# Will this change to a Trainium2 kernel pass its check?

The kernel runs 3 model parts in a row (persimmon, moonl, qwen317) on the 8 cores of one Trainium2 chip. It is written with Tile and Bass and kept as a source tree under src/, which a build step joins into one file. The check builds it, runs it in the instruction-level simulator with the race detector on, and compares the outputs with a reference. The source before the change passes.

## The change

~~~diff
--- a/src/schedule.py
+++ b/src/schedule.py
@@ -19,16 +19,19 @@
 from src.qwen317 import plan as q_plan
 from src.qwen317 import prepare as q_prepare
 from src.qwen317 import project as q_project
-def persimmon_projections(job):
+def numbered(m, name, numbers):
+    return [getattr(m, f"{name}{i}") for i in numbers]
+def sender(job):
+    return lambda tile: getattr(job.mem, f"send{tile % 3}")
+def persimmon_opening(job):
     with job.section():
         projected, job.own_rows = p_opening.projections(job, p_plan.VECTORS + m_plan.VECTORS + q_plan.VECTORS)
         m_plan.load_projections(job, [projected])
-def persimmon_block(job):
-    m, x = job.mem, job.exchange
-    received = [getattr(m, f"recv{i}") for i in range(6)]
+def persimmon_attention_up(job):
+    m, x = job.mem, job.exchange
+    received = numbered(m, "recv", range(6))
     with x.block([*(r[:] for r in received), m.gathered0[:], m.gathered1[:]], sends=8):
-        attention = p_attention.begin(job)
-        steps = attention.tiles(range(6), lambda t: getattr(m, f"send{t % 3}"))
+        steps = p_attention.begin(job).tiles(range(6), sender(job))
         for t in range(6):
             with job.section():
                 _, rows, copies = next(steps)
@@ -38,8 +41,7 @@
                 with job.section():
                     p_middle.norm_rows(job, 0, job.own_rows[0])
                 x.gather(m.gathered0[:], m.flipped0[:])
-        for _ in steps:
-            raise AssertionError("attention has steps left")
+        assert next(steps, None) is None
         up = p_mlp.Up(job)
         with job.section():
             up.blocks(0, range(0, 4))
@@ -52,104 +54,128 @@
             m_plan.load_gate_up(job, [raised])
             m_plan.load_attention(job, [raised])
             m_attention.silence_copy(job)
+    job.up_ready = up.ready
+def enter_moonl(job, half):
+    m = job.mem
+    rows = getattr(m, f"rows{half}")
+    with job.section():
+        ready = p_tail.rows_out(job, half, m.ring(6, 7))[-1:]
+        job.tail_marks[half] = ready
+        own_x = rows[: m_config.rows(half), : m_config.WIDTH]
+        own, flipped = m_enter.norm_flip(job, half, own_x, "moonl_g_a", (m.banks[4], m.banks[5]), ready)
+        job.result([own], flipped)
+    job.exchange.gather(getattr(m, f"tokens{half}")[:], own[:])
+    return own, flipped
+def latent_moonl(job, half, own, flipped):
+    m = job.mem
+    with job.section():
+        job.touch(own)
+        lat, mark = m_enter.latent(job, half, own, flipped, m.banks[6], m.banks[7])
+        job.result([lat], [mark])
+    job.exchange.gather(getattr(m, f"latent{half}")[:], lat[:])
+def persimmon_down_moonl_entry(job):
+    m, x = job.mem, job.exchange
+    received = numbered(m, "recv", range(6))
+    gathers = [m.tokens0, m.tokens1, m.latent0, m.latent1]
+    job.tail_marks, job.normed2_read, job.latn_read = [None, None], None, None
+    with x.block([*(r[:] for r in received), *(g[:] for g in gathers)], sends=10):
+        banks = m.ring(0, 1, 2, 3)
+        for t in range(6):
+            rows = sender(job)(t)
+            with job.section():
+                copies, lowered = p_mlp.down(job, t, rows, banks, (job.up_ready, *job.wdn_marks))
+                job.result([rows], copies)
+            x.scatter(received[t][:], rows[:])
+            if t == 3:
+                entered = enter_moonl(job, 0)
+            if t == 4:
+                latent_moonl(job, 0, *entered)
+        projection = m_project.Projection(job)
+        with job.section():
+            m_plan.load_down(job, [lowered])
+            q_plan.load_keys(job, [lowered])
+            m_project.turn_tables(job, m.banks[4], [lowered])
+            job.result([m.tokens0], [projection.queries(0)])
+        entered = enter_moonl(job, 1)
+        with job.section():
+            job.result([m.latent0], projection.keys_values(0))
+        latent_moonl(job, 1, *entered)
+    return projection
+def moonl_attention(job, projection):
+    m, x = job.mem, job.exchange
+    received = numbered(m, "recv", range(5))
+    narrow = lambda t: t[:, : m_config.WIDTH]
+    attention = m_attention.begin(job, projection.marks)
+    with x.block([r[:] for r in received[:3]], sends=3):
+        steps = attention.tiles(m_config.HALVES[0], sender(job))
+        for t in m_config.HALVES[0]:
+            with job.section():
+                _, rows, copies = next(steps)
+                job.result([rows], copies)
+            x.scatter(narrow(received[t]), narrow(rows))
+        assert next(steps, None) is None
+    with job.section():
+        read = projection.queries(1)
+        full, moved = projection.keys_values(1)
+        job.result([m.tokens1, m.latent1], [read, full, moved])
+        q_plan.load_weights(job, [full])
+        q_plan.load_small(job, [full])
+        q_prepare.tables(job)
     y0 = [job.nc.dram_tensor(f"y0_rows{half}", [8, 48, 2048], BF16) for half in range(2)]
-    with x.block([*(r[:] for r in received), *(y[:, :, :] for y in y0)], sends=8):
-        banks, job.tail_marks = m.ring(0, 1, 2, 3), []
-        for t in range(6):
-            rows = getattr(m, f"send{t % 3}")
-            with job.section():
-                copies, lowered = p_mlp.down(job, t, rows, banks, (up.ready, *job.wdn_marks))
-                job.result([rows], copies)
-            x.scatter(received[t][:], rows[:])
-            if t in (4, 5):
-                half = t - 4
+    buffers = [*(r[:] for r in received[3:]), m.tokens0[:], m.tokens1[:], *(y[:, :, :] for y in y0)]
+    with x.block(buffers, sends=6):
+        steps = attention.tiles(m_config.HALVES[1], sender(job))
+        for t in m_config.HALVES[1]:
+            with job.section():
+                _, rows, copies = next(steps)
+                job.result([rows], copies)
+            x.scatter(narrow(received[t]), narrow(rows))
+            if t == 3:
                 with job.section():
-                    job.tail_marks.append(p_tail.rows_out(job, half, m.ring(6, 7))[-1:])
-                    if half:
-                        m_plan.load_down(job, [lowered])
-                        q_plan.load_keys(job, [lowered])
-                        q_plan.load_small(job, [lowered])
-                        m_project.turn_tables(job, m.banks[4], [lowered])
-                        q_prepare.tables(job)
-                        job.key_marks = [None] * 8
-                        q_prepare.flip_keys(job, range(16), m.ring(4, 5))
-                x.gather_rows(y0[half][:, :, :], getattr(m, f"rows{half}")[:])
-    for half in range(2):
-        p_tail.store(job, half, y0[half])
-def moonl_block(job):
-    m, x = job.mem, job.exchange
-    tokens, latents = [m.tokens0, m.tokens1], [m.latent0, m.latent1]
-    job.normed2_read = job.latn_read = None
-    flips = (m.banks[4], m.banks[5])
-    with x.block([t[:] for t in tokens + latents], sends=4):
+                    own = m_middle.norm_rows(job, 0, m.ring(7, 4), (m.banks[4], m.banks[5]))
+                x.gather(m.tokens0[:], own[:])
+        assert next(steps, None) is None
+        with job.section():
+            own = m_middle.norm_rows(job, 1, m.ring(7, 4), (m.banks[4], m.banks[5]))
+        x.gather(m.tokens1[:], own[:])
+        with job.section():
+            q_prepare.clear(job, [attention.read])
+            job.key_marks = [None] * 8
+            q_prepare.flip_keys(job, range(16), m.ring(0, 1, 2, 3))
+        gate_up = m_mlp.GateUp(job)
+        job.act.preload_act_table_set("silu_and_others")
         for half in range(2):
-            rows = getattr(m, f"rows{half}")[: m_config.rows(half), : m_config.WIDTH]
-            with job.section():
-                own, flipped = m_enter.norm_flip(job, half, rows, "moonl_g_a", flips, job.tail_marks[half])
-                job.touch(getattr(m, f"rows{half}"))
-                job.result([own], flipped)
-            x.gather(tokens[half][:], own[:])
-            with job.section():
-                job.touch(own)
-                lat, mark = m_enter.latent(job, half, own, flipped, m.banks[6], m.banks[7])
-                job.result([lat], [mark])
-            x.gather(latents[half][:], lat[:])
-        with job.section():
-            projection = m_project.Projection(job)
-            for half in range(2):
-                read = projection.queries(half)
-                full, moved = projection.keys_values(half)
-                job.result([tokens[half], latents[half]], [read, full, moved])
-            job.projected = full
-    received = [getattr(m, f"recv{i}") for i in range(6)]
-    with x.block([*(r[:] for r in received[:5]), *(t[:] for t in tokens)], sends=7):
-        attention = m_attention.begin(job, projection.marks)
-        steps = attention.tiles(range(5), lambda t: getattr(m, f"send{t % 3}"))
-        for t in range(5):
-            with job.section():
-                if t == 0:
-                    q_plan.load_weights(job, [job.projected])
-                _, rows, copies = next(steps)
-                job.result([rows], copies)
-            x.scatter(received[t][:, : m_config.WIDTH], rows[:, : m_config.WIDTH])
-            if t >= 3:
-                with job.section():
-                    own = m_middle.norm_rows(job, t - 3, m.ring(7, 4), flips)
-                x.gather(tokens[t - 3][:], own[:])
-        for _ in steps:
-            raise AssertionError("attention has steps left")
-        job.act.preload_act_table_set("silu_and_others")
-        gate_up = m_mlp.GateUp(job)
-        for half in range(2):
-            with job.section():
-                if half == 0:
-                    q_prepare.clear(job, [attention.read])
+            with job.section():
                 full = gate_up.blocks(half, range(m_config.HIDDEN_BLOCKS))
-                job.result([tokens[half]], [full])
-        job.gated = full
+                job.result([getattr(m, f"tokens{half}")], [full])
+            x.gather_rows(y0[half][:, :, :], getattr(m, f"rows{half}")[:])
+    with job.section():
+        q_plan.load_values(job, [full])
+    return gate_up, y0
+def moonl_down(job, gate_up):
+    m, x = job.mem, job.exchange
+    received = numbered(m, "recv", range(6))
+    narrow = lambda t: t[:, : m_config.WIDTH]
     y1 = [job.nc.dram_tensor(f"y1_rows{half}", [8, m_config.rows(half), m_config.WIDTH], BF16) for half in range(2)]
-    outs = [*(r[:] for r in received[:5]), received[5][:, : m_config.WIDTH], *(y[:, :, :] for y in y1)]
-    with x.block(outs, sends=8):
+    buffers = [*(r[:] for r in received[:5]), narrow(received[5]), *(y[:, :, :] for y in y1)]
+    with x.block(buffers, sends=8):
         banks = m.ring(0, 1, 2, 3)
         for t in (3, 4, 0, 1, 2):
-            rows = getattr(m, f"send{t % 3}")
-            with job.section():
-                if t == 3:
-                    q_plan.load_values(job, [job.gated])
+            rows = sender(job)(t)
+            with job.section():
                 copies, _ = m_mlp.down(job, t, rows, banks, gate_up.ready)
                 job.result([rows], copies)
-            x.scatter(received[t][:, : m_config.WIDTH], rows[:, : m_config.WIDTH])
-            if t in (4, 2):
-                half = 1 if t == 4 else 0
+            x.scatter(narrow(received[t]), narrow(rows))
+            if t in (1, 2):
+                half = 1 if t == 1 else 0
                 own = getattr(m, f"rows{half}")
                 with job.section():
                     m_tail.rows_out(job, half, m.ring(6, 7))
                 if half:
-                    x.stack_rows(received[5][:, : m_config.WIDTH], own[16:32, : m_config.WIDTH])
+                    x.stack_rows(narrow(received[5]), own[16:32, : m_config.WIDTH])
                 x.gather_rows(y1[half][:, :, :], own[: m_config.rows(half), : m_config.WIDTH])
-    for half in range(2):
-        m_tail.store(job, half, y1[half])
-def qwen317_block(job):
+    return y1
+def qwen317(job):
     m, x = job.mem, job.exchange
     banks, flip_bank = m.ring(0, 1, 2, 3), m.banks[4]
     with x.block([m.recv0[:]], sends=1):
@@ -172,8 +198,14 @@
     m_plan.place(job.mem)
     q_plan.place(job.mem)
     with job.tc.manual_schedule():
-        persimmon_projections(job)
-        persimmon_block(job)
-        moonl_block(job)
-        qwen317_block(job)
+        persimmon_opening(job)
+        persimmon_attention_up(job)
+        projection = persimmon_down_moonl_entry(job)
+        gate_up, y0 = moonl_attention(job, projection)
+        y1 = moonl_down(job, gate_up)
+        for half in range(2):
+            p_tail.store(job, half, y0[half])
+        qwen317(job)
+        for half in range(2):
+            m_tail.store(job, half, y1[half])
 
~~~

## Review

The change splits the block functions of src/schedule.py into new exchange blocks and moves the flips, tables and loads between them. The first question is what the unchanged src/schedule.py states, including block boundaries and the order of its sections.

~~~text
$ cat -n src/schedule.py | sed -n '1,80p'
1	from src.common.arena import BF16
2	from src.moonl import attention as m_attention
3	from src.moonl import config as m_config
4	from src.moonl import enter as m_enter
5	from src.moonl import middle as m_middle
6	from src.moonl import mlp as m_mlp
7	from src.moonl import plan as m_plan
8	from src.moonl import project as m_project
9	from src.moonl import tail as m_tail
10	from src.persimmon import attention as p_attention
11	from src.persimmon import middle as p_middle
12	from src.persimmon import mlp as p_mlp
13	from src.persimmon import opening as p_opening
14	from src.persimmon import plan as p_plan
15	from src.persimmon import tail as p_tail
16	from src.qwen317 import attend as q_attend
17	from src.qwen317 import enter as q_enter
18	from src.qwen317 import finish as q_finish
19	from src.qwen317 import plan as q_plan
20	from src.qwen317 import prepare as q_prepare
21	from src.qwen317 import project as q_project
22	def persimmon_projections(job):
23	    with job.section():
24	        projected, job.own_rows = p_opening.projections(job, p_plan.VECTORS + m_plan.VECTORS + q_plan.VECTORS)
25	        m_plan.load_projections(job, [projected])
26	def persimmon_block(job):
27	    m, x = job.mem, job.exchange
28	    received = [getattr(m, f"recv{i}") for i in range(6)]
29	    with x.block([*(r[:] for r in received), m.gathered0[:], m.gathered1[:]], sends=8):
30	        attention = p_attention.begin(job)
31	        steps = attention.tiles(range(6), lambda t: getattr(m, f"send{t % 3}"))
32	        for t in range(6):
33	            with job.section():
34	                _, rows, copies = next(steps)
35	                job.result([rows], copies)
36	            x.scatter(received[t][:], rows[:])
37	            if t == 4:
38	                with job.section():
39	                    p_middle.norm_rows(job, 0, job.own_rows[0])
40	                x.gather(m.gathered0[:], m.flipped0[:])
41	        for _ in steps:
42	            raise AssertionError("attention has steps left")
43	        up = p_mlp.Up(job)
44	        with job.section():
45	            up.blocks(0, range(0, 4))
46	            p_middle.norm_rows(job, 1, job.own_rows[1])
47	        x.gather(m.gathered1[:], m.flipped1[:])
48	        with job.section():
49	            up.blocks(0, range(4, 8))
50	        with job.section():
51	            raised = up.blocks(1, range(8))
52	            m_plan.load_gate_up(job, [raised])
53	            m_plan.load_attention(job, [raised])
54	            m_attention.silence_copy(job)
55	    y0 = [job.nc.dram_tensor(f"y0_rows{half}", [8, 48, 2048], BF16) for half in range(2)]
56	    with x.block([*(r[:] for r in received), *(y[:, :, :] for y in y0)], sends=8):
57	        banks, job.tail_marks = m.ring(0, 1, 2, 3), []
58	        for t in range(6):
59	            rows = getattr(m, f"send{t % 3}")
60	            with job.section():
61	                copies, lowered = p_mlp.down(job, t, rows, banks, (up.ready, *job.wdn_marks))
62	                job.result([rows], copies)
63	            x.scatter(received[t][:], rows[:])
64	            if t in (4, 5):
65	                half = t - 4
66	                with job.section():
67	                    job.tail_marks.append(p_tail.rows_out(job, half, m.ring(6, 7))[-1:])
68	                    if half:
69	                        m_plan.load_down(job, [lowered])
70	                        q_plan.load_keys(job, [lowered])
71	                        q_plan.load_small(job, [lowered])
72	                        m_project.turn_tables(job, m.banks[4], [lowered])
73	                        q_prepare.tables(job)
74	                        job.key_marks = [None] * 8
75	                        q_prepare.flip_keys(job, range(16), m.ring(4, 5))
76	                x.gather_rows(y0[half][:, :, :], getattr(m, f"rows{half}")[:])
77	    for half in range(2):
78	        p_tail.store(job, half, y0[half])
79	def moonl_block(job):
80	    m, x = job.mem, job.exchange
~~~

The question is where the persimmon tiles, recv, send, rows and y tiles lie in memory.

~~~text
$ cat -n src/persimmon/plan.py | sed -n '1,80p'
1	import concourse.bass as bass
2	from src.common import attend
3	from src.common.arena import BF16, F32
4	EIGHT = ("core_a", "core_b", "hbm")
5	SHARDS = {
6	    **{f"persimmon_w_{n}": (None, EIGHT) for n in ("q", "k", "v", "up")},
7	    **{f"persimmon_b_{n}": (EIGHT,) for n in ("q", "k", "v", "up")},
8	    **{f"persimmon_w_{n}": (EIGHT, None) for n in ("o", "down")},
9	}
10	VECTORS = [f"persimmon_{n}" for n in ("g_m", "b_m", "b_up")]
11	def place(mem):
12	    put = mem.place
13	    put("x", (128, 6, 2048), BF16, 0, (0, 0))
14	    put("gathered0", (128, 8, 16, 48), BF16, 0, (1, 4))
15	    put("gathered1", (128, 8, 16, 48), BF16, 12288, (1, 4))
16	    put("hT", (128, 16, 768), BF16, 24576, (0, 0))
17	    for i in range(6):
18	        put(f"recv{i}", (128, 2048), BF16, 24576 + 4096 * i, (1, 11))
19	    put("wqkv", (128, 3, 16, 256), BF16, 49152, (0, 0))
20	    put("wup", (128, 16, 1024), BF16, 73728, (0, 4))
21	    put("wdn", (128, 8, 2048), BF16, 106496, (0, 6))
22	    put("wo", (128, 2, 2048), BF16, 139264, (0, 2))
23	    put("qkT", (128, 4, 768), BF16, 147456, (0, 2))
24	    put("v", (128, 6, 256), BF16, 153600, (0, 2))
25	    put("hidT", (128, 8, 6, 128), BF16, 139264, (3, 6))
26	    for i in range(2):
27	        put(f"qk{i}", (128, 8, 64), F32, 156672 + 2048 * i, (0, 0))
28	        put(f"turned{i}", (128, 8, 64), F32, 160768 + 2048 * i, (0, 0))
29	        put(f"squares{i}", (128, 8, 64), F32, 164864 + 2048 * i, (0, 0))
30	        put(f"crossed{i}", (128, 8, 32), F32, 168960 + 1024 * i, (0, 0))
31	        put(f"qkr{i}", (128, 512), BF16, 171008 + 1024 * i, (0, 0))
32	        put(f"qk_sums{i}", (128, 16), F32, 173056 + 64 * i, (0, 0))
33	    put("turn_a", (128, 6, 2, 64), F32, 173184, (0, 0))
34	    put("turn_b", (128, 6, 2, 32), F32, 176256, (0, 0))
35	    put("angles", (128, 2, 6, 16), BF16, 177792, (0, 0))
36	    put("head_gain", (128, 2, 64), F32, 183744, (0, 0))
37	    put("small_rows", (1, 896), BF16, 184256, (0, 0))
38	    put("norm_cols16", (128, 2, 16), BF16, 179968, (0, 0))
39	    put("norm_cols", (128, 2, 16), F32, 180032, (0, 0))
40	    put("qkv_bias", (128, 768), BF16, 178432, (0, 0))
41	    put("table32", (128, 560), F32, 181248, (0, 0))
42	    put("vec_rows", (128, 128), BF16, 183488, (0, 0))
43	    put("res0", (48, 2048), F32, 156672, (1, 7))
44	    put("res1", (48, 2048), F32, 164864, (1, 7))
45	    for i in range(2):
46	        put(f"relu{i}", (128, 384), F32, 151552 + 1536 * i, (3, 4))
47	    attend.place(mem, "p_", 173056, (1, 2))
48	    for i in range(3):
49	        put(f"send{i}", (128, 2048), BF16, 181248 + 4096 * i, (1, 11))
50	    put("flipped0", (128, 16, 48), BF16, 193536, (1, 4))
51	    put("flipped1", (128, 16, 48), BF16, 195072, (1, 4))
52	    put("rows0", (48, 2048), BF16, 196608, (1, 11))
53	    put("rows1", (48, 2048), BF16, 200704, (1, 11))
54	    put("table16", (128, 560), BF16, 204800, (0, 11))
55	    put("vec_cols", (128, 128), F32, 205920, (0, 11))
56	    put("bias_rows", (33, 2048), BF16, 206432, (0, 7))
57	    put("ones", (33, 128), BF16, 211776, (0, 7))
58	    put("room", (128, 32), F32, 210528, (0, 11))
59	    put("room2", (128, 32), F32, 210656, (0, 11))
60	    put("eps", (128, 2), F32, 210784, (0, 11))
61	def load_inputs(job):
62	    m, ins, load = job.mem, job.ins, job.stream.load
63	    job.touch(m.wqkv, m.angles, m.norm_cols16)
64	    x = ins["persimmon_x"]
65	    tile = lambda t: load(m.x[:, t, :], x[128 * t : 128 * t + 128, :])
66	    job.x_marks = [tile(0)]
67	    cols = [load(m.norm_cols16[:, j, :], ins[f"persimmon_{n}"].rearrange("(p k) -> p k", k=16)) for j, n in enumerate(("g_a", "b_a"))]
68	    job.x_marks += [tile(1), tile(2)]
69	    job.norm_cols_marks, job.wqkv_marks = cols, [[] for _ in range(4)]
70	    for part in range(4):
71	        for j, n in enumerate("qkv"):
72	            w = ins[f"persimmon_w_{n}"].rearrange("(p k) c -> p k c", k=16)
73	            ks = slice(4 * part, 4 * part + 4)
74	            job.wqkv_marks[part].append(load(m.wqkv[:, j, ks, :], w[:, ks, :]))
75	    job.x_marks += [tile(t) for t in range(3, 6)]
76	def load_rows(job, batch):
77	    m, ins, at = job.mem, job.ins, 0
78	    job.touch(m.small_rows, m.angles)
79	    for n in ("b_q", "b_k", "b_v", "g_qn", "g_kn"):
80	        src = ins[f"persimmon_{n}"].rearrange("(o c) -> o c", o=1)
~~~

The question is which offsets src/moonl/plan.py gives to tokens, latent and the weights, and what its loads wait for.

~~~text
$ cat -n src/moonl/plan.py | sed -n '16,95p'
16	    put = mem.place
17	    put("tokens0", (128, 8, 12, 48), BF16, 0, (5, 9))
18	    put("tokens1", (128, 8, 12, 32), BF16, 9216, (5, 9))
19	    put("latent0", (128, 8, 4, 48), BF16, 15360, (5, 7))
20	    put("latent1", (128, 8, 4, 32), BF16, 18432, (5, 7))
21	    put("v2", (128, 5, 256), BF16, 20480, (7, 8))
22	    put("krT", (128, 5, 128), BF16, 23040, (7, 8))
23	    put("wq2", (128, 12, 384), BF16, 49152, (1, 7))
24	    put("wkv", (128, 12, 448), BF16, 58368, (1, 7))
25	    put("wlift", (128, 3, 512), BF16, 69120, (1, 7))
26	    put("wgu", (128, 12, 1024), BF16, 73728, (5, 9))
27	    put("wo2", (128, 2, 1536), BF16, 98304, (5, 8))
28	    put("wdn2", (128, 4, 1536), BF16, 139264, (7, 10))
29	    put("qnT", (128, 2, 5, 128), BF16, 151552, (7, 8))
30	    put("knT", (128, 2, 5, 128), BF16, 154112, (7, 8))
31	    put("hid2T", (128, 4, 5, 128), BF16, 151552, (9, 10))
32	    put("res20", (48, 1536), F32, 156672, (8, 11))
33	    put("res21", (32, 1536), F32, 164864, (8, 11))
34	    attend.place(mem, "m_", 173056, (8, 8))
35	    put("own0", (128, 12, 48), BF16, 193536, (5, 10))
36	    put("ownlat0", (128, 4, 48), BF16, 194688, (5, 10))
37	    put("own1", (128, 12, 32), BF16, 195072, (5, 10))
38	    put("ownlat1", (128, 4, 32), BF16, 195840, (5, 10))
39	    put("normed2", (48, 1536), BF16, 130048, (7, 10))
40	    put("lat32", (48, 128), F32, 104448, (5, 7))
41	    put("latn", (48, 512), BF16, 133120, (7, 7))
42	    put("room3", (128, 8), F32, 210816, (5, 11))
43	    put("own_angles", (48, 2, 2, 32), BF16, 210848, (1, 7))
44	    put("angles2", (128, 2, 5, 32), BF16, 211104, (1, 7))
45	    put("odd_flag", (128, 1), F32, 211744, (0, 8))
46	    put("qrT", (128, 5, 128), BF16, 122880, (7, 8))
47	    put("wide_angles", (128, 5, 128), BF16, 176896, (7, 7))
48	    put("latp", (128, 3, 5, 128), BF16, 173056, (7, 7))
49	    put("qt", (128, 384), F32, 135424, (7, 7))
50	    put("qx", (128, 384), F32, 136960, (7, 7))
51	    put("qraw", (128, 384), BF16, 138496, (7, 7))
52	    for i in range(2):
53	        put(f"turn2_{i}", (128, 5, 128), F32, 124160 + 2560 * i, (7, 7))
54	        put(f"silu{i}", (128, 384), F32, 134144 + 1536 * i, (9, 9))
55	def load_projections(job, after):
56	    m, ins, load = job.mem, job.ins, job.stream.load
57	    job.touch(m.wq2, m.wkv, m.wlift, m.angles2, m.own_angles, m.odd_flag)
58	    odd = job.rank % 2
59	    by_block = lambda name: ins[f"moonl_{name}"].rearrange("(k p) c -> p k c", p=128)
60	    job.wkv_mark = load(m.wkv[:], by_block("w_kv"), after)
61	    job.wq2_marks = []
62	    for h in range(2):
63	        for first, width, at in ((0, 128, 128 * h), (128, 64, 256 + 64 * h)):
64	            src = by_block("w_q")[:, :, bass.ds(odd * 192 + (192 * h + first), width)]
65	            job.wq2_marks.append(load(m.wq2[:, :, at : at + width], src, after))
66	    job.wlift_mark = load(m.wlift[:], by_block("w_lift")[:, :, bass.ds(odd * 256, 512)], after)
67	    job.angle2_marks = []
68	    for j, n in enumerate(("cos", "sin")):
69	        src = ins[f"moonl_{n}"]
70	        job.angle2_marks.append(load(m.angles2[:, j], src.rearrange("(t p) c -> p t c", p=128)))
71	        for t in range(5):
72	            half, at = t // 3, 16 * (t % 3)
73	            own = src[bass.ds(job.rank * 16 + 128 * t, 16), :]
74	            job.angle2_marks.append(load(m.own_angles[at : at + 16, half, j, :], own))
75	    flags = job.nc.inline_tensor(np.repeat(np.array([[1.0], [0.0]], np.float32), 128, axis=1), name="odd_flags")
76	    job.flag_mark = load(m.odd_flag[:], flags[bass.ds(odd, 1), :].rearrange("o p -> p o"))
77	def load_attention(job, after):
78	    m, odd = job.mem, job.rank % 2
79	    job.touch(m.wo2)
80	    wo = job.ins["moonl_w_o"][bass.ds(odd * 128, 256), :].rearrange("(k p) c -> p k c", p=128)
81	    job.wo2_mark = job.stream.load(m.wo2[:], wo, after)
82	def load_gate_up(job, after):
83	    m, load = job.mem, job.stream.load
84	    job.touch(m.wgu)
85	    job.wgu_marks = []
86	    for j, n in enumerate(("gate", "up")):
87	        w = job.ins[f"moonl_w_{n}"].rearrange("(k p) c -> p k c", p=128)
88	        for i in range(2):
89	            ks = slice(6 * i, 6 * i + 6)
90	            job.wgu_marks.append(load(m.wgu[:, ks, 512 * j : 512 * j + 512], w[:, ks, :], after))
91	def load_down(job, after):
92	    m = job.mem
93	    job.touch(m.wdn2)
94	    w = job.ins["moonl_w_down"].rearrange("(k p) c -> p k c", p=128)
95	    job.wdn2_marks = [job.stream.load(m.wdn2[:, 2 * i : 2 * i + 2, :], w[:, 2 * i : 2 * i + 2, :], after) for i in range(2)]
~~~

The placing helpers and the bank ring have not been shown. The question is how src/common/arena.py places tiles and whether it checks overlaps between them.

~~~text
$ cat -n src/common/arena.py | sed -n '1,33p'
1	from concourse import mybir
2	from src.common.order import Ring
3	F32, BF16 = mybir.dt.float32, mybir.dt.bfloat16
4	SIZE = {F32: 4, BF16: 2}
5	BASE = 16512
6	BYTES = 212736
7	class Bank:
8	    def __init__(self, pair, half):
9	        self.pair = pair
10	        self.f32 = pair[:, 512 * half : 512 * half + 512]
11	        self.b16 = self.f32.bitcast(BF16)
12	        self.free = None
13	class Arena:
14	    def __init__(self, nc):
15	        self.nc, self.placed, self.mem = nc, [], {}
16	        self.slab = nc.alloc_sbuf_tensor("slab", [128, BYTES], mybir.dt.uint8)
17	        self.pairs = [nc.alloc_psum_tensor(f"pair{i}", [128, 1024], F32) for i in range(4)]
18	        self.banks = [Bank(self.pairs[i // 2], i % 2) for i in range(8)]
19	    def place(self, name, shape, dtype, at, phases):
20	        size = SIZE[dtype]
21	        for n in shape[1:]:
22	            size *= n
23	        assert at % 32 == 0 and at + size <= BYTES, (name, at, size)
24	        for other, lo, hi, first, last in self.placed:
25	            apart = at >= hi or lo >= at + size or phases[0] > last or first > phases[1]
26	            assert apart, f"{name} at {at}+{size} meets {other} at {lo}..{hi}"
27	        self.placed.append((name, at, at + size, *phases))
28	        self.mem[name] = self.nc.alloc_sbuf_tensor_at(name, list(shape), dtype, offset=BASE + at)
29	        return self.mem[name]
30	    def __getattr__(self, name):
31	        return self.__dict__["mem"][name]
32	    def ring(self, *numbers):
33	        return Ring(self.banks[i] for i in numbers)
~~~

src/moonl/plan.py line 39 puts normed2 at 130048 and line 41 latn at 133120, inside wdn (106496, 32768 bytes) from src/persimmon/plan.py line 21. The question is which tiles norm_flip and latent in src/moonl/enter.py write and after which waits.

~~~text
$ cat -n src/moonl/enter.py | sed -n '1,50p'
1	from concourse import mybir
2	from src.common.flip import flip_rows
3	from src.common.norms import inverse_root
4	from src.common.order import hold
5	from src.common.tables import column
6	from src.moonl.config import BLOCKS, EPS, LATENT, LATENT_BLOCKS, WIDTH, rows
7	Op, Act = mybir.AluOpType, mybir.ActivationFunctionType
8	def norm_flip(job, half, src, gain, banks, wait):
9	    m, n = job.mem, rows(half)
10	    out, normed, room = getattr(m, f"own{half}"), m.normed2[:n, :], m.room3
11	    job.touch(m.normed2, room)
12	    hold(job.act, *wait, job.normed2_read)
13	    squared = job.A.tick(job.act.activation(normed, src, Act.Square, accum_out=room[:n, 0:1]))
14	    scaled = inverse_root(job, room[:n, 1:2], room[:n, 0:1], 1.0 / WIDTH, EPS, squared)
15	    hold(job.dve, scaled)
16	    ready = job.V.tick(job.dve.tensor_scalar(normed, src, room[:n, 1:2], None, Op.mult))
17	    marks, job.normed2_read = flip_rows(job, normed, n, BLOCKS, banks, out, gain, None, (ready,))
18	    return out, marks
19	def latent(job, half, own, flipped, bank, flip_bank):
20	    m, n, pe, act, dve = job.mem, rows(half), job.pe, job.act, job.dve
21	    out, lat, room, spin = getattr(m, f"ownlat{half}"), m.latn, m.room3, m.lat32
22	    job.touch(m.wkv, lat, room, spin, m.own_angles, m.table16, m.vec_cols, bank.pair, flip_bank.pair)
23	    hold(pe, *flipped, job.wkv_mark, bank.free)
24	    for k in range(BLOCKS):
25	        last = pe.matmul(bank.f32[:n, :448], own[:, k, :], m.wkv[:, k, :], start=k == 0, stop=k == BLOCKS - 1)
26	    full = job.P.tick(last)
27	    hold(act, full, job.latn_read)
28	    squared = job.A.tick(act.activation(lat[:n, :LATENT], bank.f32[:n, :LATENT], Act.Square, accum_out=room[:n, 2:3]))
29	    scaled = inverse_root(job, room[:n, 3:4], room[:n, 2:3], 1.0 / LATENT, EPS, squared)
30	    hold(dve, scaled, *job.angle2_marks)
31	    dve.tensor_scalar(lat[:n, :LATENT], bank.f32[:n, :LATENT], room[:n, 3:4], None, Op.mult)
32	    cos, sin = m.own_angles[:n, half, 0, :], m.own_angles[:n, half, 1, :]
33	    lo, hi = bank.f32[:n, LATENT : LATENT + 32], bank.f32[:n, LATENT + 32 : LATENT + 64]
34	    for i, (a, b) in enumerate(((lo, cos), (hi, sin), (hi, cos), (lo, sin))):
35	        bank.free = job.V.tick(dve.tensor_tensor(spin[:n, 32 * i : 32 * i + 32], a, b, Op.mult))
36	    hold(dve, bank.free)
37	    for copy in range(2):
38	        at = LATENT + 64 * copy
39	        dve.tensor_tensor(lat[:n, at : at + 32], spin[:n, 0:32], spin[:n, 32:64], Op.subtract)
40	        ready = job.V.tick(dve.tensor_tensor(lat[:n, at + 32 : at + 64], spin[:n, 64:96], spin[:n, 96:128], Op.add))
41	    hold(pe, ready, flip_bank.free)
42	    for k in range(LATENT_BLOCKS + 1):
43	        piece = flip_bank.b16[:, n * k : n * k + n]
44	        last = pe.transpose(piece, lat[:n, 128 * k : 128 * k + 128], job.ident[:n, :n])
45	    job.latn_read = job.P.tick(last)
46	    hold(act, job.latn_read)
47	    for k in range(LATENT_BLOCKS):
48	        act.activation(out[:, k, :], flip_bank.b16[:, n * k : n * k + n], Act.Copy, scale=column(job, "moonl_g_c", k))
49	    flip_bank.free = job.A.tick(act.activation(out[:, 3, :], flip_bank.b16[:, 3 * n : 4 * n], Act.Copy))
50	    return out, flip_bank.free
~~~

The question is which reads of wdn remain in src/persimmon/mlp.py down for each tile.

~~~text
$ cat -n src/persimmon/mlp.py | sed -n '1,41p'
1	from concourse import mybir
2	from src.common.order import Ring, Slot, hold
3	from src.common.products import partial_sums
4	from src.persimmon.config import BLOCKS, HIDDEN_BLOCKS, WIDTH
5	Op, Act = mybir.AluOpType, mybir.ActivationFunctionType
6	class Up:
7	    def __init__(self, job):
8	        m = job.mem
9	        self.job, self.banks = job, m.ring(0, 1, 2, 3)
10	        self.relus = Ring([Slot(m.relu0), Slot(m.relu1)])
11	    def blocks(self, half, which):
12	        job, m, pe, act, dve = self.job, self.job.mem, self.job.pe, self.job.act, self.job.dve
13	        tokens = getattr(m, f"gathered{half}")
14	        job.result([tokens], [])
15	        job.touch(m.wup, m.hidT, m.vec_cols)
16	        for h in which:
17	            bank, slot = self.banks.next(), self.relus.next()
18	            job.touch(bank.pair, slot.t)
19	            hold(pe, bank.free)
20	            for k in range(BLOCKS):
21	                if k % 4 == 0:
22	                    hold(pe, job.wup_marks[k // 4])
23	                w = m.wup[:, k, 128 * h : 128 * h + 128]
24	                last = pe.matmul(bank.f32[:, :384], w, tokens[:, :, k, :], start=k == 0, stop=k == BLOCKS - 1)
25	            full = job.P.tick(last)
26	            hold(act, full, slot.free)
27	            bias = m.vec_cols[:, job.vec_first["persimmon_b_up"] + h :][:, :1]
28	            bank.free = job.A.tick(act.activation(slot.t[:], bank.f32[:, :384], Act.Relu, bias=bias))
29	            hold(dve, bank.free)
30	            out = m.hidT[:, h, 3 * half : 3 * half + 3, :].rearrange("p t (r i) -> p r t i", i=16)
31	            src = slot.t[:].rearrange("p (r t i) -> p r t i", r=8, t=3)
32	            slot.free = job.V.tick(dve.tensor_tensor(out, src, src, Op.mult))
33	        self.ready = slot.free
34	        job.results.append(full)
35	        return full
36	def down(job, tile, out, banks, wait):
37	    m = job.mem
38	    job.touch(m.hidT, m.wdn)
39	    rows = lambda k: m.hidT[:, k, tile, :]
40	    weights = lambda k, cut: m.wdn[:, k, cut]
41	    return partial_sums(job, banks, rows, HIDDEN_BLOCKS, weights, WIDTH, out, wait)
~~~

src/moonl/enter.py lines 11 to 16 write normed2 on act and dve, while src/persimmon/mlp.py lines 38 to 41 read wdn for each tile. Hazards: wdn bytes overwritten at t == 3 and t == 4, lost normed2 and latn waits, banks, exchange counts. The question is what src/persimmon/tail.py reads and waits for, since the change calls it at t == 3.

~~~text
$ cat -n src/persimmon/tail.py | sed -n '1,18p'
1	from src.common.fold import fold
2	from src.common.order import hold
3	from src.persimmon.config import HALVES, TILES, WIDTH
4	ROWS = 48
5	def rows_out(job, half, banks):
6	    m = job.mem
7	    rows, res = getattr(m, f"rows{half}"), getattr(m, f"res{half}")
8	    received = [getattr(m, f"recv{t}") for t in HALVES[half]]
9	    job.touch(res, m.ones, m.bias_rows)
10	    hold(job.pe, job.bias_row_marks[1], job.ones_ready)
11	    bias = m.ones[32:33, :], m.bias_rows[32:33, :]
12	    marks, read = fold(job, received, ROWS, WIDTH, banks, res, rows, bias)
13	    job.result([rows, *received], [*marks, read])
14	    return marks
15	def store(job, half, source):
16	    out = job.outs[0].rearrange("(t r i) d -> r t i d", t=TILES, r=8)
17	    for j, t in enumerate(HALVES[half]):
18	        job.sp.dma_start(out[:, t], source[:, 16 * j : 16 * j + 16, :])
~~~

The tail and fold order decide whether the wdn reads of t == 3 precede the normed2 write. The question is which engine folds the received tiles in src/common/fold.py and which marks it returns to rows_out.

~~~text
$ cat -n src/common/fold.py | sed -n '1,21p'
1	from concourse import mybir
2	from src.common.order import hold
3	from src.common.tables import adder
4	Op = mybir.AluOpType
5	def fold(job, received, rows, width, banks, base, out, bias=None):
6	    pe, dve, marks = job.pe, job.dve, []
7	    job.touch(job.mem.table16)
8	    for n in range(width // 512):
9	        bank, cut = banks.next(), slice(512 * n, 512 * n + 512)
10	        job.touch(bank.pair)
11	        hold(pe, bank.free)
12	        if bias:
13	            pe.matmul(bank.f32[:rows, :], bias[0][:, :rows], bias[1][:, cut], start=True, stop=False)
14	        for j, tile in enumerate(received):
15	            first, ends = not bias and j == 0, j == len(received) - 1
16	            last = pe.matmul(bank.f32[:rows, :], adder(job, j, rows), tile[:, cut], start=first, stop=ends)
17	        full = job.P.tick(last)
18	        hold(dve, full)
19	        bank.free = job.V.tick(dve.tensor_tensor(out[:, cut], bank.f32[:rows, :], base[:, cut], Op.add))
20	        marks.append(bank.free)
21	    return marks, full
~~~

flip_rows decides how the tensor engine reads normed2 before the next down tile. The question is which engine and which waits src/common/flip.py uses.

~~~text
$ cat -n src/common/flip.py | sed -n '1,28p'
1	from concourse import mybir
2	from src.common.order import hold
3	from src.common.tables import column
4	Op, Act = mybir.AluOpType, mybir.ActivationFunctionType
5	def flip_rows(job, src, rows, blocks, banks, out, gain, bias=None, wait=()):
6	    pe, half, marks = job.pe, (blocks + 1) // 2, []
7	    job.touch(job.mem.table16, job.mem.vec_cols)
8	    hold(pe, *wait)
9	    for which, bank in enumerate(banks):
10	        ks = range(half) if which == 0 else range(half, blocks)
11	        job.touch(bank.pair)
12	        hold(pe, bank.free)
13	        for at, k in enumerate(ks):
14	            last = pe.transpose(bank.b16[:, rows * at : rows * at + rows], src[:, 128 * k : 128 * k + 128], job.ident[:rows, :rows])
15	        full = job.P.tick(last)
16	        hold(job.dve if which else job.act, full)
17	        for at, k in enumerate(ks):
18	            piece, g = bank.b16[:, rows * at : rows * at + rows], column(job, gain, k)
19	            b = column(job, bias, k) if bias else None
20	            if which == 0:
21	                last = job.act.activation(out[:, k, :], piece, Act.Identity, bias=b if bias else 0.0, scale=g)
22	            elif bias:
23	                last = job.dve.tensor_scalar(out[:, k, :], piece, g, b, Op.mult, Op.add)
24	            else:
25	                last = job.dve.tensor_scalar(out[:, k, :], piece, g, None, Op.mult)
26	        bank.free = (job.V if which else job.A).tick(last)
27	        marks.append(bank.free)
28	    return marks, full
~~~

src/persimmon/mlp.py line 41 hands wdn to partial_sums in src/common/products.py. The question is which engine reads it and whether every block k and column of wdn is read for each tile.

~~~text
$ cat -n src/common/products.py | sed -n '1,21p'
1	from concourse import mybir
2	from src.common.order import hold
3	Act = mybir.ActivationFunctionType
4	def partial_sums(job, banks, rows, blocks, weights, width, out, wait=(), tokens=128):
5	    pe, marks = job.pe, []
6	    hold(pe, *wait)
7	    for n in range(width // 512):
8	        bank, cut = banks.next(), slice(512 * n, 512 * n + 512)
9	        job.touch(bank.pair)
10	        hold(pe, bank.free)
11	        for k in range(blocks):
12	            last = pe.matmul(bank.f32[:tokens, :], rows(k), weights(k, cut), start=k == 0, stop=k == blocks - 1)
13	        full = job.P.tick(last)
14	        if n % 2:
15	            hold(job.dve, full)
16	            bank.free = job.V.tick(job.dve.tensor_copy(out[:, cut], bank.f32[:tokens, :]))
17	        else:
18	            hold(job.act, full)
19	            bank.free = job.A.tick(job.act.activation(out[:, cut], bank.f32[:tokens, :], Act.Copy))
20	        marks.append(bank.free)
21	    return marks, full
~~~

src/common/products.py line 12 reads wdn on pe for every k and column, and src/common/flip.py line 14 reads normed2 on pe too, so these meet in pe order. The question is which lib lines name uninitialized reads or invalidated memory.

~~~text
$ grep -rnE 'uninit|invalidat.*(read|tensor|memory|range)|(read|tensor|memory|range).*invalidat|not (been )?written|never written|memref_at|tensor_at' lib/concourse
(library or docs, not printed)
~~~

The uninit grep pointed to bass_interp_rust.pyi lines 453 and 1131 to 1165. The question is what the simulator's constructor says of reads of unwritten or taken memory.

~~~text
$ cat -n lib/concourse/bass_interp_rust.pyi | sed -n '1120,1180p'
(library or docs, not printed)
~~~

The pe order leaves bad read and wrong values for wdn. bass_interp_rust.pyi describes tracking of which tile last wrote each byte. The scheduler's treatment of the new section order was not read. The question is how the check judges the wdn reads after normed2 is written.

## Verdict

1. The change runs enter_moonl(job, 0) after persimmon down tile 3 and latent_moonl after tile 4. Before, moonl_block ran norm_flip and latent after all six down tiles.
2. src/persimmon/plan.py line 21 puts wdn at 106496 with 8 * 2048 * 2 = 32768 bytes per partition, up to 139264. src/moonl/plan.py line 39 puts normed2 at 130048 and line 41 puts latn at 133120, both inside it. The arena's assertion lets overlapping bytes pass where the declared phases lie apart, here (0, 6) against (7, 10) and (7, 7), which the change leaves as they are.
3. src/moonl/enter.py lines 13 and 16 write normed2. Then src/common/products.py line 12 reads every block and column of wdn for tiles 4 and 5. No later reload of wdn stands in the schedule.
4. Race on these bytes: the fold on pe follows tile 3's matmuls, and act holds its mark. The transposes on pe hold the dve mark of the write and precede tile 4's matmuls. The accesses are ordered, so a race is closed for normed2.
5. Exchange counts: 6 + 4 = 10, 3, and 2 + 2 + 2 = 6 sends match the blocks. Semaphore reuse between blocks was not read.
6. Open: the build's treatment of the order (deadlock), flip_keys on banks 0 to 3, and the mlp of moonl.
7. The simulator likely reports tile 4's wdn read as bytes last written by normed2, rather than only wrong values.

Forecast: bad read.

## The check

~~~text
tile_stack_persimmon_moonl_qwen317.py: 38 modules, 1704 lines
E   concourse.bass_interp.WorkerFailure: Worker process crashed during simulation: 1 (exit code 1), 2 (exit code 1), 3 (exit code 1), 4 (exit code 1), 5 (exit code 1), 6 (exit code 1), 7 (exit code 1), 8 (exit code 1)
E   Worker 1 raised RuntimeError: Attempt to read data for sbuf tensor timed_kernel/wdn_108 (id: 19) accessed memory that's potentially conflicting with
E     - timed_kernel/normed2_188 (debug: Some(OpDebugInfo(OpDebugInfoData { op_name: None, tensorizer_id: None, filename: Some("tile_stack_persimmon_moonl_qwen317.py"), lineno: Some(56), bass_funcname: Some("common_arena__Arena.place"), kernel_name: Some("test_tile_stack_persimmon_moonl_qwen317:timed_kernel"), 
E    [len(self.mem_ids) = 140]
E   caused by RuntimeError: in instruction I-3349: OpDebugInfo(OpDebugInfoData { op_name: None, tensorizer_id: None, filename: Some("tile_stack_persimmon_moonl_qwen317.py"), lineno: Some(509), bass_funcname: Some("common_products__partial_sums"), kernel_name: Some("test_tile_stack_persimmon_moonl_qwen317:timed_kernel"), 
E   (The other workers' errors are in this exception's `raised`, and on stderr.)
1 failed
~~~

## Finding the cause

The check answered the question: it names a read of wdn in partial_sums whose bytes conflict with normed2, as traced. The next question is which put lines of src/ place tiles whose declared phases and offsets bound a free 3072-byte place for normed2 and 1024 bytes for latn.

~~~text
$ grep -rnE '(put|place)\(.*\(|alloc_sbuf' src
src/qwen317/plan.py:12:    put("kcache", (128, 16, 512), BF16, 106496, (7, 11))
src/qwen317/plan.py:13:    put("wqkv3", (128, 16, 512), BF16, 57344, (8, 11))
src/qwen317/plan.py:14:    put("wo3", (128, 2, 2048), BF16, 49152, (8, 11))
src/qwen317/plan.py:15:    put("vcache", (128, 16, 4, 128), BF16, 73728, (10, 11))
src/qwen317/plan.py:16:    put("spread_q", (128, 16, 32), BF16, 98304, (9, 11))
src/qwen317/plan.py:17:    put("spread_p", (128, 4, 16, 32), BF16, 99328, (9, 11))
src/qwen317/plan.py:18:    put("gain3", (32, 2, 128), BF16, 206432, (8, 11))
src/qwen317/plan.py:19:    put("angles3", (32, 2, 64), BF16, 206944, (8, 11))
src/qwen317/plan.py:20:    put("turn3", (32, 2, 2, 128), F32, 207200, (8, 11))
src/qwen317/plan.py:21:    put("pick", (32, 2), F32, 209248, (8, 11))
src/qwen317/plan.py:22:    put("x3", (16, 2048), F32, 0, (11, 11))
src/qwen317/plan.py:23:    put("h3", (16, 2048), BF16, 8192, (11, 11))
src/qwen317/plan.py:24:    put("h3T", (128, 16, 32), BF16, 23424, (11, 11))
src/qwen317/plan.py:25:    put("qk3", (32, 2, 128), F32, 12800, (11, 11))
src/qwen317/plan.py:26:    put("v3", (32, 128), F32, 13824, (11, 11))
src/qwen317/plan.py:27:    put("turned3", (32, 2, 128), F32, 14336, (11, 11))
src/qwen317/plan.py:28:    put("crossed3", (32, 2, 128), F32, 15360, (11, 11))
src/qwen317/plan.py:29:    put("junk3", (32, 128), F32, 16384, (11, 11))
src/qwen317/plan.py:30:    put("qkr3", (32, 2, 128), BF16, 16896, (11, 11))
src/qwen317/plan.py:31:    put("stats3", (32, 16), F32, 17408, (11, 11))
src/qwen317/plan.py:32:    put("p3", (32, 512), BF16, 17472, (11, 11))
src/qwen317/plan.py:33:    put("mix3", (32, 128), F32, 18496, (11, 11))
src/qwen317/plan.py:34:    put("mixr3", (32, 128), BF16, 19008, (11, 11))
src/qwen317/plan.py:35:    put("mixT3", (128, 32), BF16, 19264, (11, 11))
src/qwen317/plan.py:36:    put("y3", (16, 2048), BF16, 19328, (11, 11))
src/moonl/plan.py:17:    put("tokens0", (128, 8, 12, 48), BF16, 0, (5, 9))
src/moonl/plan.py:18:    put("tokens1", (128, 8, 12, 32), BF16, 9216, (5, 9))
src/moonl/plan.py:19:    put("latent0", (128, 8, 4, 48), BF16, 15360, (5, 7))
src/moonl/plan.py:20:    put("latent1", (128, 8, 4, 32), BF16, 18432, (5, 7))
src/moonl/plan.py:21:    put("v2", (128, 5, 256), BF16, 20480, (7, 8))
src/moonl/plan.py:22:    put("krT", (128, 5, 128), BF16, 23040, (7, 8))
src/moonl/plan.py:23:    put("wq2", (128, 12, 384), BF16, 49152, (1, 7))
src/moonl/plan.py:24:    put("wkv", (128, 12, 448), BF16, 58368, (1, 7))
src/moonl/plan.py:25:    put("wlift", (128, 3, 512), BF16, 69120, (1, 7))
src/moonl/plan.py:26:    put("wgu", (128, 12, 1024), BF16, 73728, (5, 9))
src/moonl/plan.py:27:    put("wo2", (128, 2, 1536), BF16, 98304, (5, 8))
src/moonl/plan.py:28:    put("wdn2", (128, 4, 1536), BF16, 139264, (7, 10))
src/moonl/plan.py:29:    put("qnT", (128, 2, 5, 128), BF16, 151552, (7, 8))
src/moonl/plan.py:30:    put("knT", (128, 2, 5, 128), BF16, 154112, (7, 8))
src/moonl/plan.py:31:    put("hid2T", (128, 4, 5, 128), BF16, 151552, (9, 10))
(112 lines in all)
~~~

norm_rows of moonl runs at t == 3 of the second attention half and may also use tiles near the new place. The question is which tiles src/moonl/middle.py writes and reads.

~~~text
$ cat -n src/moonl/middle.py | sed -n '1,14p'
1	from src.common.fold import fold
2	from src.common.order import hold
3	from src.moonl.config import HALVES, WIDTH, rows
4	from src.moonl.enter import norm_flip
5	def norm_rows(job, half, fold_banks, flip_banks):
6	    m, n = job.mem, rows(half)
7	    x, res = getattr(m, f"rows{half}"), getattr(m, f"res2{half}")
8	    received = [getattr(m, f"recv{t}")[:, :WIDTH] for t in HALVES[half]]
9	    job.touch(x, res)
10	    hold(job.dve, *job.tail_marks[half])
11	    marks, read = fold(job, received, n, WIDTH, fold_banks, x[:n, :], res[:])
12	    out, flipped = norm_flip(job, half, res[:], "moonl_g_m", flip_banks, marks)
13	    job.result([out, *(getattr(m, f"recv{t}") for t in HALVES[half])], [*flipped, read])
14	    return out
~~~

flip_keys now uses banks 0 to 3 after the attention, which was left open. The question is which bank marks and tiles src/qwen317/prepare.py waits for in flip_keys, tables and clear.

~~~text
$ cat -n src/qwen317/prepare.py | sed -n '1,42p'
1	from concourse import mybir
2	from src.common.order import hold
3	from src.qwen317.config import SCALE
4	Op = mybir.AluOpType
5	def flip_keys(job, sequences, banks):
6	    m, pe = job.mem, job.pe
7	    job.touch(m.kcache, m.table16)
8	    for pair in range(sequences.start // 2, sequences.stop // 2):
9	        bank = banks.next()
10	        job.touch(bank.pair)
11	        hold(pe, bank.free, job.kcache_marks[pair // 2])
12	        for i in range(8):
13	            src = m.kcache[:, 2 * pair + i // 4, 128 * (i % 4) : 128 * (i % 4) + 128]
14	            last = pe.transpose(bank.b16[:, 128 * i : 128 * i + 128], src, job.ident)
15	        full = job.P.tick(last)
16	        dst = m.kcache[:, 2 * pair : 2 * pair + 2, :].rearrange("p b k -> p (b k)")
17	        if pair % 2:
18	            hold(job.act, full)
19	            bank.free = job.A.tick(job.act.activation(dst, bank.b16, mybir.ActivationFunctionType.Copy))
20	        else:
21	            hold(job.dve, full)
22	            bank.free = job.V.tick(job.dve.tensor_copy(dst, bank.b16))
23	        job.key_marks[pair] = bank.free
24	def tables(job):
25	    m, pool, G = job.mem, job.pool, job.G
26	    job.touch(m.gain3, m.angles3, m.turn3)
27	    hold(pool, *job.small3_marks)
28	    for j, scale in ((0, SCALE), (1, 1.0)):
29	        for part, sign in ((0, -scale), (1, scale)):
30	            to, other = slice(64 * part, 64 * part + 64), slice(64 - 64 * part, 128 - 64 * part)
31	            a, b = m.turn3[:, 0, j, to], m.turn3[:, 1, j, to]
32	            pool.tensor_tensor(a, m.gain3[:, j, to], m.angles3[:, 0, :], Op.mult)
33	            last = G.tick(pool.tensor_tensor(b, m.gain3[:, j, other], m.angles3[:, 1, :], Op.mult))
34	            hold(pool, last)
35	            pool.tensor_scalar(a, a, scale, None, Op.mult)
36	            job.turn3_ready = G.tick(pool.tensor_scalar(b, b, sign, None, Op.mult))
37	def clear(job, after):
38	    m, pool = job.mem, job.pool
39	    job.touch(m.spread_q, m.spread_p)
40	    hold(pool, *after)
41	    pool.memset(m.spread_q[:], 0.0)
42	    job.cleared = job.G.tick(pool.memset(m.spread_p[:], 0.0))
~~~

The moonl mlp was also left open. The question is which banks and tiles src/moonl/mlp.py uses and whether any of them lies on the places considered for normed2 and latn.

~~~text
$ cat -n src/moonl/mlp.py | sed -n '1,41p'
1	from concourse import mybir
2	from src.common.order import Ring, Slot, hold
3	from src.common.products import partial_sums
4	from src.moonl.config import BLOCKS, HALVES, HIDDEN_BLOCKS, WIDTH
5	Op, Act = mybir.AluOpType, mybir.ActivationFunctionType
6	class GateUp:
7	    def __init__(self, job):
8	        m = job.mem
9	        self.job, self.banks = job, m.ring(0, 1, 2, 3)
10	        self.silus = Ring([Slot(m.silu0), Slot(m.silu1)])
11	    def blocks(self, half, which):
12	        job, m, pe, act, dve = self.job, self.job.mem, self.job.pe, self.job.act, self.job.dve
13	        tokens, tiles = getattr(m, f"tokens{half}"), HALVES[half]
14	        width = 128 * len(tiles)
15	        job.touch(m.wgu, m.hid2T)
16	        hold(pe, *job.wgu_marks)
17	        for h in which:
18	            slot, fulls, banks = self.silus.next(), [], [self.banks.next() for _ in range(2)]
19	            for j, bank in enumerate(banks):
20	                job.touch(bank.pair, slot.t)
21	                hold(pe, bank.free)
22	                for k in range(BLOCKS):
23	                    w = m.wgu[:, k, 512 * j + 128 * h : 512 * j + 128 * h + 128]
24	                    last = pe.matmul(bank.f32[:, :width], w, tokens[:, :, k, :], start=k == 0, stop=k == BLOCKS - 1)
25	                fulls.append(job.P.tick(last))
26	            hold(act, fulls[0], slot.free)
27	            banks[0].free = job.A.tick(act.activation(slot.t[:, :width], banks[0].f32[:, :width], Act.Silu))
28	            hold(dve, fulls[1], banks[0].free)
29	            order = dict(r=8, t=len(tiles))
30	            out = m.hid2T[:, h, tiles[0] : tiles[-1] + 1, :].rearrange("p t (r i) -> p r t i", r=8)
31	            gate = slot.t[:, :width].rearrange("p (r t i) -> p r t i", **order)
32	            up = banks[1].f32[:, :width].rearrange("p (r t i) -> p r t i", **order)
33	            banks[1].free = slot.free = job.V.tick(dve.tensor_tensor(out, gate, up, Op.mult))
34	        self.ready = slot.free
35	        return fulls[1]
36	def down(job, tile, out, banks, wait):
37	    m = job.mem
38	    job.touch(m.hid2T, m.wdn2)
39	    rows = lambda k: m.hid2T[:, k, tile, :]
40	    weights = lambda k, cut: m.wdn2[:, k, cut]
41	    return partial_sums(job, banks, rows, HIDDEN_BLOCKS, weights, WIDTH, out, (wait, *job.wdn2_marks))
~~~

The question is what src/moonl/project.py writes and reads in keys_values, as half 1 now runs after three attention tiles.

~~~text
$ cat -n src/moonl/project.py | sed -n '73,102p'
73	    def keys_values(self, half):
74	        job, m, pe, dve, act = self.job, self.job.mem, self.job.pe, self.job.dve, self.job.act
75	        latent, tiles = getattr(m, f"latent{half}"), HALVES[half]
76	        part, width = slice(tiles[0], tiles[-1] + 1), 128 * len(tiles)
77	        job.touch(m.wlift, m.knT, m.krT, m.v2, m.latp)
78	        by_tile = lambda ap: ap.rearrange("p t (r i) -> p r t i", r=8)
79	        for k in range(LATENT_BLOCKS + 1):
80	            dst = m.latp[:, k, part, :] if k < LATENT_BLOCKS else m.krT[:, part, :]
81	            moved = dve.tensor_copy(by_tile(dst), latent[:, :, k, :].rearrange("p r (t i) -> p r t i", i=16))
82	        moved = job.V.tick(moved)
83	        self.note("kr", half, moved)
84	        hold(pe, job.wlift_mark, moved)
85	        source = lambda k: m.latp[:, k, part, :].rearrange("p t c -> p (t c)")
86	        for h in range(HEADS):
87	            bank, full = self.columns(half, lambda k: m.wlift[:, k, 256 * h : 256 * h + PLAIN], LATENT_BLOCKS, source)
88	            hold(act, full)
89	            dst = m.knT[:, h, part, :].rearrange("p t c -> p (t c)")
90	            bank.free = job.A.tick(act.activation(dst, bank.f32[:, :width], Act.Copy))
91	            self.note("kn", half, bank.free)
92	        values = m.wlift[:].rearrange("p k (h e) -> p k h e", h=HEADS)
93	        for t in tiles:
94	            bank = self.banks.next()
95	            job.touch(bank.pair)
96	            hold(pe, bank.free)
97	            for k in range(LATENT_BLOCKS):
98	                last = pe.matmul(bank.f32[:, :256], m.latp[:, k, t, :], values[:, k, :, PLAIN:], start=k == 0, stop=k == LATENT_BLOCKS - 1)
99	            full = job.P.tick(last)
100	            hold(dve, full)
101	            bank.free = self.marks["v"][t] = job.V.tick(dve.tensor_copy(m.v2[:, t, :], bank.f32[:, :256]))
102	        return full, moved
~~~

The schedule's changed functions now stand in src/schedule.py. The question is whether the order of enter_moonl, latent_moonl, turn_tables and keys_values in the new source matches the diff, to bound the life of normed2 and latn.

~~~text
$ cat -n src/schedule.py | sed -n '56,135p'
56	            m_attention.silence_copy(job)
57	    job.up_ready = up.ready
58	def enter_moonl(job, half):
59	    m = job.mem
60	    rows = getattr(m, f"rows{half}")
61	    with job.section():
62	        ready = p_tail.rows_out(job, half, m.ring(6, 7))[-1:]
63	        job.tail_marks[half] = ready
64	        own_x = rows[: m_config.rows(half), : m_config.WIDTH]
65	        own, flipped = m_enter.norm_flip(job, half, own_x, "moonl_g_a", (m.banks[4], m.banks[5]), ready)
66	        job.result([own], flipped)
67	    job.exchange.gather(getattr(m, f"tokens{half}")[:], own[:])
68	    return own, flipped
69	def latent_moonl(job, half, own, flipped):
70	    m = job.mem
71	    with job.section():
72	        job.touch(own)
73	        lat, mark = m_enter.latent(job, half, own, flipped, m.banks[6], m.banks[7])
74	        job.result([lat], [mark])
75	    job.exchange.gather(getattr(m, f"latent{half}")[:], lat[:])
76	def persimmon_down_moonl_entry(job):
77	    m, x = job.mem, job.exchange
78	    received = numbered(m, "recv", range(6))
79	    gathers = [m.tokens0, m.tokens1, m.latent0, m.latent1]
80	    job.tail_marks, job.normed2_read, job.latn_read = [None, None], None, None
81	    with x.block([*(r[:] for r in received), *(g[:] for g in gathers)], sends=10):
82	        banks = m.ring(0, 1, 2, 3)
83	        for t in range(6):
84	            rows = sender(job)(t)
85	            with job.section():
86	                copies, lowered = p_mlp.down(job, t, rows, banks, (job.up_ready, *job.wdn_marks))
87	                job.result([rows], copies)
88	            x.scatter(received[t][:], rows[:])
89	            if t == 3:
90	                entered = enter_moonl(job, 0)
91	            if t == 4:
92	                latent_moonl(job, 0, *entered)
93	        projection = m_project.Projection(job)
94	        with job.section():
95	            m_plan.load_down(job, [lowered])
96	            q_plan.load_keys(job, [lowered])
97	            m_project.turn_tables(job, m.banks[4], [lowered])
98	            job.result([m.tokens0], [projection.queries(0)])
99	        entered = enter_moonl(job, 1)
100	        with job.section():
101	            job.result([m.latent0], projection.keys_values(0))
102	        latent_moonl(job, 1, *entered)
103	    return projection
104	def moonl_attention(job, projection):
105	    m, x = job.mem, job.exchange
106	    received = numbered(m, "recv", range(5))
107	    narrow = lambda t: t[:, : m_config.WIDTH]
108	    attention = m_attention.begin(job, projection.marks)
109	    with x.block([r[:] for r in received[:3]], sends=3):
110	        steps = attention.tiles(m_config.HALVES[0], sender(job))
111	        for t in m_config.HALVES[0]:
112	            with job.section():
113	                _, rows, copies = next(steps)
114	                job.result([rows], copies)
115	            x.scatter(narrow(received[t]), narrow(rows))
116	        assert next(steps, None) is None
117	    with job.section():
118	        read = projection.queries(1)
119	        full, moved = projection.keys_values(1)
120	        job.result([m.tokens1, m.latent1], [read, full, moved])
121	        q_plan.load_weights(job, [full])
122	        q_plan.load_small(job, [full])
123	        q_prepare.tables(job)
124	    y0 = [job.nc.dram_tensor(f"y0_rows{half}", [8, 48, 2048], BF16) for half in range(2)]
125	    buffers = [*(r[:] for r in received[3:]), m.tokens0[:], m.tokens1[:], *(y[:, :, :] for y in y0)]
126	    with x.block(buffers, sends=6):
127	        steps = attention.tiles(m_config.HALVES[1], sender(job))
128	        for t in m_config.HALVES[1]:
129	            with job.section():
130	                _, rows, copies = next(steps)
131	                job.result([rows], copies)
132	            x.scatter(narrow(received[t]), narrow(rows))
133	            if t == 3:
134	                with job.section():
135	                    own = m_middle.norm_rows(job, 0, m.ring(7, 4), (m.banks[4], m.banks[5]))
~~~

src/moonl/middle.py line 12 shows norm_flip also serves norm_rows, so normed2 stays in use during the attention. Bytes 178176 to 181248 suit the entry only. The question is whether src/moonl/tail.py touches rows before it overwrites rows that y0 sends read.

~~~text
$ cat -n src/moonl/tail.py | sed -n '1,14p'
1	from src.common.fold import fold
2	from src.common.order import hold
3	from src.moonl.config import HALVES, TILES, WIDTH, rows
4	def rows_out(job, half, banks):
5	    m, n = job.mem, rows(half)
6	    out, res = getattr(m, f"rows{half}"), getattr(m, f"res2{half}")
7	    received = [getattr(m, f"recv{t}")[:, :WIDTH] for t in HALVES[half]]
8	    job.touch(res)
9	    marks, read = fold(job, received, n, WIDTH, banks, res[:], out[:n, :])
10	    job.result([out, *(getattr(m, f"recv{t}") for t in HALVES[half])], [*marks, read])
11	def store(job, half, source):
12	    out = job.outs[1].rearrange("(t r i) d -> r t i d", t=TILES, r=8)
13	    for j, t in enumerate(HALVES[half]):
14	        job.sp.dma_start(out[:, t], source[:, 16 * j : 16 * j + 16, :])
~~~

The question is which lines of src/ call norm_flip, so that a second scratch tile can be passed to every caller.

~~~text
$ grep -rnE 'norm_flip|lat32|room3' src
src/moonl/plan.py:40:    put("lat32", (48, 128), F32, 104448, (5, 7))
src/moonl/plan.py:42:    put("room3", (128, 8), F32, 210816, (5, 11))
src/moonl/enter.py:8:def norm_flip(job, half, src, gain, banks, wait):
src/moonl/enter.py:10:    out, normed, room = getattr(m, f"own{half}"), m.normed2[:n, :], m.room3
src/moonl/enter.py:21:    out, lat, room, spin = getattr(m, f"ownlat{half}"), m.latn, m.room3, m.lat32
src/moonl/middle.py:4:from src.moonl.enter import norm_flip
src/moonl/middle.py:12:    out, flipped = norm_flip(job, half, res[:], "moonl_g_m", flip_banks, marks)
src/schedule.py:65:        own, flipped = m_enter.norm_flip(job, half, own_x, "moonl_g_a", (m.banks[4], m.banks[5]), ready)
~~~

src/moonl/tail.py line 10 lists rows in the section's result, though line 8 touches res and not rows; whether this orders the y0 sends was not shown. The norm_flip callers are src/moonl/middle.py line 12 and src/schedule.py line 65. Does the check pass once the entry has its own scratch tile and latn leaves wdn?

The message names a read of wdn in partial_sums over bytes last written through normed2. src/schedule.py line 90 now enters moonl after down tile 3: norm_flip, src/moonl/enter.py lines 13 and 16, writes normed2 at 130048 to 133120, inside wdn at 106496 to 139264. Down tiles 4 and 5 then read that wdn. Line 92 would do the same through latn at 133120 after tile 4. The patch gives the entry a tile normed1 at 178176, whose 3072 bytes end at 181248 where send0 begins and which starts where wide_angles ends (176896 + 1280). latn goes to 104960 to 105984, after lat32 and before 106496. norm_rows keeps normed2, because the moonl attend tiles occupy 173056 to 180256 while it runs.

~~~diff
--- a/src/moonl/enter.py
+++ b/src/moonl/enter.py
@@ -5,10 +5,10 @@
 from src.common.tables import column
 from src.moonl.config import BLOCKS, EPS, LATENT, LATENT_BLOCKS, WIDTH, rows
 Op, Act = mybir.AluOpType, mybir.ActivationFunctionType
-def norm_flip(job, half, src, gain, banks, wait):
+def norm_flip(job, half, src, gain, banks, wait, scratch):
     m, n = job.mem, rows(half)
-    out, normed, room = getattr(m, f"own{half}"), m.normed2[:n, :], m.room3
-    job.touch(m.normed2, room)
+    out, normed, room = getattr(m, f"own{half}"), scratch[:n, :], m.room3
+    job.touch(scratch, room)
     hold(job.act, *wait, job.normed2_read)
     squared = job.A.tick(job.act.activation(normed, src, Act.Square, accum_out=room[:n, 0:1]))
     scaled = inverse_root(job, room[:n, 1:2], room[:n, 0:1], 1.0 / WIDTH, EPS, squared)
--- a/src/moonl/middle.py
+++ b/src/moonl/middle.py
@@ -9,7 +9,7 @@
     job.touch(x, res)
     hold(job.dve, *job.tail_marks[half])
     marks, read = fold(job, received, n, WIDTH, fold_banks, x[:n, :], res[:])
-    out, flipped = norm_flip(job, half, res[:], "moonl_g_m", flip_banks, marks)
+    out, flipped = norm_flip(job, half, res[:], "moonl_g_m", flip_banks, marks, m.normed2)
     job.result([out, *(getattr(m, f"recv{t}") for t in HALVES[half])], [*flipped, read])
     return out
 
--- a/src/moonl/plan.py
+++ b/src/moonl/plan.py
@@ -38,7 +38,8 @@
     put("ownlat1", (128, 4, 32), BF16, 195840, (5, 10))
     put("normed2", (48, 1536), BF16, 130048, (7, 10))
     put("lat32", (48, 128), F32, 104448, (5, 7))
-    put("latn", (48, 512), BF16, 133120, (7, 7))
+    put("latn", (48, 512), BF16, 104960, (5, 7))
+    put("normed1", (48, 1536), BF16, 178176, (5, 7))
     put("room3", (128, 8), F32, 210816, (5, 11))
     put("own_angles", (48, 2, 2, 32), BF16, 210848, (1, 7))
     put("angles2", (128, 2, 5, 32), BF16, 211104, (1, 7))
--- a/src/schedule.py
+++ b/src/schedule.py
@@ -62,7 +62,7 @@
         ready = p_tail.rows_out(job, half, m.ring(6, 7))[-1:]
         job.tail_marks[half] = ready
         own_x = rows[: m_config.rows(half), : m_config.WIDTH]
-        own, flipped = m_enter.norm_flip(job, half, own_x, "moonl_g_a", (m.banks[4], m.banks[5]), ready)
+        own, flipped = m_enter.norm_flip(job, half, own_x, "moonl_g_a", (m.banks[4], m.banks[5]), ready, m.normed1)
         job.result([own], flipped)
     job.exchange.gather(getattr(m, f"tokens{half}")[:], own[:])
     return own, flipped
~~~

The arena accepts the two places, and the wdn reads of tiles 4 and 5 find wdn's own bytes. The kernel likely passes. The largest remaining risk is a further read or race in the later sections that the first failure hid.

~~~text
tile_stack_persimmon_moonl_qwen317.py: 38 modules, 1705 lines
Relative error of output 0 in the simulator: 3.856e-03
Relative error of output 1 in the simulator: 5.331e-03
Relative error of output 2 in the simulator: 5.075e-03
1 passed
~~~

The fix was run again with one part left out at a time (lines of the changed kernel):
- src/moonl/enter.py:8: needed; without it: E   TypeError: moonl_enter__norm_flip() takes 6 positional arguments but 7 were given
- src/moonl/enter.py:10: needed; without it: E   concourse.bass_interp.WorkerFailure: Worker process crashed during simulation: 1 (exit code 1), 2 (exit code 1), 3 (exit code 1), 4 (exit code 1), 5 (exit code 1), 6 (exit code 1), 7 (exit code 1)
- src/moonl/middle.py:12: needed; without it: E   TypeError: moonl_enter__norm_flip() missing 1 required positional argument: 'scratch'
- src/moonl/plan.py:41: needed; without it: E   KeyError: 'normed1'
- src/schedule.py:65: needed; without it: E   TypeError: moonl_enter__norm_flip() missing 1 required positional argument: 'scratch'

## Why

The change calls enter_moonl for half 0 after persimmon down tile 3. There norm_flip in src/moonl/enter.py wrote normed2, at 130048 to 133120, inside wdn at 106496 to 139264, while down tiles 4 and 5 still had to read wdn. The failing run names a wdn read in partial_sums conflicting with normed2. With normed1 at 178176 and latn at 104960 the check passed; with enter.py line 10 alone left out, workers crashed again, though that printed line stops before the reason. The runs do not isolate latn, which also lay inside wdn.

Here the check failed where entry scratch inside wdn was written before the last down tile read wdn, and held where that scratch lay outside wdn or was written after the last down tile.

Read before the verdict: src/schedule.py:1-80, src/persimmon/plan.py:1-80, src/moonl/plan.py:16-95, src/common/arena.py:1-33, src/moonl/enter.py:1-50, src/persimmon/mlp.py:1-41, src/persimmon/tail.py:1-18, src/common/fold.py:1-21, src/common/flip.py:1-28, src/common/products.py:1-21, lib/concourse/bass_interp_rust.pyi:1120-1180.
